# Will this change to a Trainium2 kernel pass its check?

The kernel runs 3 model parts in a row (fnetl, yuan, dsdec) on the 8 cores of one Trainium2 chip. It is written with Tile and Bass and kept as a source tree under src/, which a build step joins into one file. The check builds it, runs it in the instruction-level simulator with the race detector on, and compares the outputs with a reference. The source before the change passes.

## The change

~~~diff
--- a/src/common/exchange.py
+++ b/src/common/exchange.py
@@ -12,6 +12,8 @@
     return Part(src, dst, dict(repeat="R p f -> S p R f"))
 def scatter(src, dst):
     return Part(src, dst, dict(rearrange="R p S f -> S p R f"))
+def scatter_tokens(src, dst):
+    return Part(src, dst, dict(rearrange="R (S b) c -> S (b R) c"))
 def scatter_rows(src, dst):
     return Part(src, dst, dict(rearrange="R (S h) c -> S R h c"))
 def to_root(src, dst, slot):
--- a/src/common/plan.py
+++ b/src/common/plan.py
@@ -31,7 +31,6 @@
     "COS2": ("K", 2400, (128, 320), bf),
     "SIN2": ("K", 3040, (128, 320), bf),
     "M3": ("K", 3680, (128, 128), bf),
-    "M3S": ("K", 3936, (128, 64), bf),
     "STAT": ("K", 4064, (128, 64), f32),
     "LNR": ("K", 4320, (128, 160), f32),
     "GCR": ("K", 4960, (3, 512), bf),
@@ -125,8 +124,9 @@
     "HID3": ("W9", 1344, (128, 6, 24), bf),
     "Y2R0": ("W11", 0, (128, 1024), bf),
     "Y2R1": ("W11", 2048, (128, 1024), bf),
-    "QS": ("W13", 0, (128, 8, 36), bf),
-    "GQ": ("W13", 576, (128, 8, 36), bf),
+    "QS": ("OUT", 0, (24, 1224), bf),
+    "GQ": ("OUT", 2464, (24, 1224), bf),
+    "KT": ("W13", 0, (128, 3), bf),
     "GC": ("OUT", 6144, (24, 2, 512), bf),
     "GCT": ("W13", 1152, (128, 2, 4, 24), bf),
     "QB": ("W13", 1920, (128, 4, 24), bf),
--- a/src/dsdec/config.py
+++ b/src/dsdec/config.py
@@ -7,7 +7,8 @@
 HID = 5472 // 8
 FT = [(128 * m, min(128, HID - 128 * m)) for m in range(6)]
 SCALE = 0.072168784
-ROW = 36
+HEAD_ROW = LATENT + TURNED
+ROW = 2 * HEAD_ROW + DOWN
 ALL = ("core_a", "core_b", "hbm")
 SPEC = {
     "dsdec_w_q": (None, ALL),
--- a/src/dsdec/new_token.py
+++ b/src/dsdec/new_token.py
@@ -1,21 +1,34 @@
 from concourse import mybir
 from src.common.layout import cols
-from src.dsdec.config import DOWN, KC, LATENT, MINE
+from src.dsdec.config import B, DOWN, HEAD_ROW, KC, LATENT, MINE
 ACTF, ALU, BF = mybir.ActivationFunctionType, mybir.AluOpType, mybir.dt.bfloat16
-def latent_row(kit, rows_bank):
+FIRST = 7 * DOWN
+def latent_row(kit, first_bank, rest_bank):
     nc, a, pe, act, dve = kit.nc, kit.arena, kit.pe, kit.act, kit.dve
-    rows = a.bank(rows_bank, 576, rows=MINE, dtype=BF)
+    down = a["GQ"][:, 2 * HEAD_ROW :]
+    first, rest = a.bank(first_bank, FIRST, rows=MINE), a.bank(rest_bank, DOWN, rows=MINE)
     for r in range(8):
-        ins = nc.tensor.transpose(rows[:, DOWN * r : DOWN * r + DOWN], a["GQ"][:DOWN, r, 30:33], a["CB"][:DOWN, :DOWN])
+        out = first[:, DOWN * r : DOWN * r + DOWN] if r < 7 else rest
+        ins = nc.tensor.matmul(out, a["CB"][:B, r:B:8], down, start=True, stop=True)
     pe.hold(nc.scalar, pe.tick(ins))
-    total, log, rate = (a["STAT"][:MINE, 48 + j : 49 + j] for j in range(3))
-    act.tick(nc.scalar.activation(a["DR"][:MINE, :LATENT], rows[:, :LATENT], ACTF.Square, accum_out=total))
-    act.chain()
-    act.tick(nc.scalar.activation(log, total, ACTF.Ln, bias=a["EPS"][:MINE], scale=1.0 / LATENT))
+    total, log, rate = a["STAT"][:MINE, 48:50], a["STAT"][:MINE, 50:51], a["STAT"][:MINE, 51:52]
+    pieces = ((slice(0, FIRST), first), (slice(FIRST, LATENT), rest[:, : LATENT - FIRST]))
+    for j, (at, piece) in enumerate(pieces):
+        act.tick(nc.scalar.activation(a["DR"][:MINE, at], piece, ACTF.Square, accum_out=total[:, j : j + 1]))
+    act.hold(nc.vector)
+    dve.hold(nc.scalar, dve.tick(nc.vector.tensor_reduce(rate, total, mybir.AxisListType.X, ALU.add)))
+    act.tick(nc.scalar.activation(log, rate, ACTF.Ln, bias=a["EPS"][:MINE], scale=1.0 / LATENT))
     act.chain()
     act.hold(nc.vector, act.tick(nc.scalar.activation(rate, log, ACTF.Exp, scale=-0.5)))
-    lat = a["LNB"][:MINE, :]
-    return dve.tick(nc.vector.scalar_tensor_tensor(lat, rows[:, :LATENT], rate, a["GCR"][:, :], ALU.mult, ALU.mult))
+    for at, piece in pieces:
+        ins = nc.vector.scalar_tensor_tensor(a["LNB"][:MINE, at], piece, rate, a["GCR"][:, at], ALU.mult, ALU.mult)
+    return dve.tick(ins)
+def key_column(kit, bank):
+    nc, a, pe, dve = kit.nc, kit.arena, kit.pe, kit.dve
+    out = a.bank(bank, B, rows=64, dtype=BF)
+    key = a["GQ"][:, 2 * HEAD_ROW + DOWN - 64 :]
+    pe.hold(nc.vector, pe.tick(nc.tensor.transpose(out, key, a["CB"][:B, :B])))
+    return dve.tick(nc.vector.tensor_copy(a["KT"][:64, :], out[:, 7:B:8]))
 def turned(kit, made, turned_bank, key_bank):
     nc, a, pe, dve = kit.nc, kit.arena, kit.pe, kit.dve
     dve.hold(nc.tensor, made)
@@ -23,7 +36,7 @@
     for k in range(KC):
         nc.tensor.transpose(out[:, 4 * k : 4 * k + 3], a["LNB"][:MINE, cols(k)], a["CB"][:MINE, :MINE])
     key = a.bank(key_bank, MINE, rows=64)
-    ins = nc.tensor.matmul(key, a["M3S"][:DOWN, :], a["GQ"][:DOWN, 7, 30:33], start=True, stop=True)
+    ins = nc.tensor.matmul(key, a["M3"][:64, 0:64], a["KT"][:64, :], start=True, stop=True)
     pe.hold(nc.vector, pe.tick(ins))
     nc.vector.tensor_copy(a["LNT"][:, 0:KC, :], out.rearrange("p (k b) -> p k b", b=4)[:, :, 0:3])
     return dve.tick(nc.vector.tensor_copy(a["LNT"][:64, KC, :], key))
--- a/src/dsdec/stage_attend.py
+++ b/src/dsdec/stage_attend.py
@@ -1,9 +1,26 @@
 from concourse import mybir
 from src.common.constants import BLOCKS
 from src.dsdec import new_token
-from src.dsdec.config import KC, MINE, TILES
+from src.dsdec.config import B, HEAD_ROW, KC, MINE, TILES
 ACTF, ALU, AX, BF = mybir.ActivationFunctionType, mybir.AluOpType, mybir.AxisListType, mybir.dt.bfloat16
 ROWS = 96
+def place_queries(kit, banks):
+    nc, a, pe, act, dve = kit.nc, kit.arena, kit.pe, kit.act, kit.dve
+    out = []
+    for head in range(2):
+        turned = a.bank(banks[head], (KC + 1) * B, dtype=BF).rearrange("p (k t) -> p k t", t=B)
+        for k in range(KC + 1):
+            rows = 128 if k < KC else 64
+            first = HEAD_ROW * head + 128 * k
+            ins = nc.tensor.transpose(turned[:rows, k, :], a["GQ"][:, first : first + rows], a["CB"][:B, :B])
+        line, engine = (act, nc.scalar) if head else (dve, nc.vector)
+        copy = nc.scalar.copy if head else nc.vector.tensor_copy
+        pe.hold(engine, pe.tick(ins))
+        place = a["QP"][:, :, :, 0:16].rearrange("p k b (r h) -> p k b r h", h=2)[:, :, :, :, head]
+        copy(place[:, 0:KC], turned[:, 0:KC, :].rearrange("p k (b r) -> p k b r", b=MINE))
+        last = copy(place[:64, KC], turned[:64, KC, :].rearrange("p (b r) -> p b r", b=MINE))
+        out.append((line, line.tick(last)))
+    return out
 def scores(kit, half):
     nc, a = kit.nc, kit.arena
     cols = slice(512 * half, 512 * half + 512)
@@ -77,12 +94,12 @@
     nc, a, pe, act, dve = kit.nc, kit.arena, kit.pe, kit.act, kit.dve
     with kit.section("dsdec_attend") as s:
         kit.warm(s, 4, 1)
-        got = a["GQ"][:, :, 0:30].rearrange("p r (k h) -> p k r h", h=2)
-        queries = a["QP"][:, :, :, 0:16].rearrange("p k b (r h) -> p (k b) r h", h=2)
-        placed = dve.tick(nc.vector.tensor_copy(queries, got))
-        row = new_token.latent_row(kit, 5)
-        kit.stream.feed(until="WU3", after=(pe, pe.n))
-        dve.hold(nc.tensor, placed)
+        placed = place_queries(kit, (0, 1))
+        row = new_token.latent_row(kit, 5, 6)
+        new_token.key_column(kit, 7)
+        kit.stream.feed(until="WD3", after=(pe, pe.n))
+        for line, count in placed:
+            line.hold(nc.tensor, count)
         counts = [scores(kit, 0)]
         turned = new_token.turned(kit, row, 7, 3)
         counts.append(scores(kit, 1))
@@ -94,8 +111,8 @@
         act.tick(nc.scalar.mul(a["CTX"][:ROWS, :], a.bank(6, 512, rows=ROWS), rate))
         s.ends(act, a["CTX"])
         s.last()
-        s.ends(pe, *a.get("QP", "LATT", "ROTT", "GQ", "CB", "LNB", "M3S", "LNT", "PR", "PD", "PRT", "LAT"))
-        s.ends(act, *a.get("DR", "STAT", "EPS", "PR", "PRT"))
-        s.ends(dve, *a.get("GQ", "QP", "LNB", "GCR", "LNT", "STAT", "PR", "PD", "PRT", "CB"))
+        s.ends(pe, *a.get("QP", "LATT", "ROTT", "GQ", "CB", "LNB", "M3", "KT", "LNT", "PR", "PD", "PRT", "LAT"))
+        s.ends(act, *a.get("QP", "DR", "STAT", "EPS", "PR", "PRT"))
+        s.ends(dve, *a.get("QP", "KT", "LNB", "GCR", "LNT", "STAT", "PR", "PD", "PRT", "CB"))
         s.ends_all(pe, act, dve)
 
--- a/src/dsdec/stage_cache.py
+++ b/src/dsdec/stage_cache.py
@@ -1,7 +1,6 @@
 from concourse import mybir
 from src.common.constants import IDENT, TURN_D
 from src.common.layout import cols
-from src.common.stream import Load
 from src.dsdec.config import KC, TILES
 ALU, BF = mybir.AluOpType, mybir.dt.bfloat16
 def turn_tiles(kit, banks, jobs):
@@ -22,24 +21,18 @@
 def prepare_weights(kit):
     nc, a, pe, act, dve = kit.nc, kit.arena, kit.pe, kit.act, kit.dve
     with kit.section("dsdec_prepare") as s:
-        nc.vector.memset(a["M3S"][:], 0.0)
         nc.vector.memset(a["QP"][:], 0.0)
-        dve.tick(nc.vector.memset(a["QS"][:], 0.0))
-        s.ends(dve, a["QS"])
         turn = nc.vector.tensor_scalar_mul(a["M3"][:64, 64:128], a["CB"][:64, TURN_D : TURN_D + 64], a["TURN3"][:64, 1:2])
         dve.tick(turn)
         dve.chain()
         m3, cos = a["M3"][:64, 0:64], a["TURN3"][:64, 0:1]
-        rotation = nc.vector.scalar_tensor_tensor(m3, a["CB"][:64, IDENT : IDENT + 64], cos, a["M3"][:64, 64:128], ALU.mult, ALU.add)
-        dve.hold(nc.scalar, dve.tick(rotation))
-        kit.stream.aside(nc.scalar, [Load("M3S", a["M3S"], a["M3S"][8:72, :], m3)])
-        s.at(kit.stream.side, kit.stream.side_count, (a["M3"],))
+        dve.tick(nc.vector.scalar_tensor_tensor(m3, a["CB"][:64, IDENT : IDENT + 64], cos, a["M3"][:64, 64:128], ALU.mult, ALU.add))
         jobs = [(a["WUKT"][:, h, :], [a["WUK"][:, k, 128 * h : 128 * h + 128] for k in range(KC)], 128) for h in range(2)]
         turn_tiles(kit, (0, 1, 2, 3), jobs + sequence_jobs(kit, 0))
         s.last()
         s.ends(pe, *a.get("WUK", "LAT", "ROT", "CB"))
         s.ends(act, *a.get("WUKT", "LATT", "ROTT"))
-        s.ends(dve, *a.get("WUKT", "LATT", "ROTT", "QP", "M3", "M3S", "TURN3"))
+        s.ends(dve, *a.get("WUKT", "LATT", "ROTT", "QP", "M3", "TURN3"))
         s.ends_all(pe, act, dve)
 def sequence_jobs(kit, b):
     a, jobs = kit.arena, []
--- a/src/dsdec/stage_enter.py
+++ b/src/dsdec/stage_enter.py
@@ -14,7 +14,7 @@
             x = a["X3T"][:, half * part : half * part + half, :]
             line.tick(copy(x, total.rearrange("p (m t) -> p m t", m=half)))
             s.ends(line, a["X3T"])
-        kit.stream.feed(16.5, after=(pe, pe.n))
+        kit.stream.feed(32.5, after=(pe, pe.n))
         s.last()
         s.ends(pe, a["CB"])
         s.ends_all(pe, act, dve)
--- a/src/dsdec/stage_ffn.py
+++ b/src/dsdec/stage_ffn.py
@@ -9,7 +9,6 @@
         ident, total = a["CB"][:, :128], a.bank(0, KD * B)
         nc.tensor.matmul(total, ident, a["X3T"][:], start=True, stop=False)
         kit.warm(s, 5, 4)
-        kit.stream.feed(until="WD3", after=(pe, pe.n))
         dve.tick(zero_tail(nc.vector, a["HID3"]))
         for r in range(8):
             ins = nc.tensor.matmul(total, ident, a["GO"][:, r, :], start=False, stop=r == 7)
@@ -42,7 +41,6 @@
             made = dve.tick(nc.vector.tensor_tensor(a["HID3"][:rows, m, :], a["SG3"][:rows, m, :], factor, MULT))
         s.ends(pe, a["H3T"])
         dve.hold(nc.tensor, made)
-        kit.stream.hold(nc.tensor, "WD3")
         for part in range(2):
             out = a.bank(3 + part, KD // 2 * B).rearrange("p (m t) -> p m t", m=KD // 2)
             for m in range(KD // 2):
--- a/src/dsdec/stage_queries.py
+++ b/src/dsdec/stage_queries.py
@@ -1,13 +1,7 @@
 from concourse import mybir
 from src.dsdec import small_norm
-from src.dsdec.config import B, DOWN, KC, KD, SCALE
+from src.dsdec.config import B, DOWN, HEAD_ROW, KD, LATENT, SCALE
 ACTF = mybir.ActivationFunctionType
-def contract(kit, out, weights, first, count, moving):
-    for k in range(KD):
-        ins = kit.nc.tensor.matmul(out, weights[:, k, first : first + count], moving[:, k, :], start=k == 0, stop=k == KD - 1)
-    return ins
-def by_owner(block, b=3):
-    return block.rearrange("p k (s b) -> p k s b", b=b)
 def run(kit):
     nc, a, pe, act, dve = kit.nc, kit.arena, kit.pe, kit.act, kit.dve
     with kit.section("dsdec_queries") as s:
@@ -16,31 +10,33 @@
         dve.hold(nc.tensor, small_norm.run(kit, x3, "dsdec_g_a", a.bank(7, B), squared=squared))
         heads = a.bank(0, 4 * B).rearrange("p (j t) -> p j t", j=4)
         for j, (first, count) in enumerate(((0, 128), (192, 128), (128, 64), (320, 64))):
-            ins = contract(kit, heads[:count, j, :], a["WQ3"], first, count, h)
+            for k in range(KD):
+                w = a["WQ3"][:, k, first : first + count]
+                ins = nc.tensor.matmul(heads[:count, j, :], w, h[:, k, :], start=k == 0, stop=k == KD - 1)
         pe.hold(nc.scalar, pe.tick(ins))
         nc.scalar.copy(a["QB"][:, 0:2, :], heads[:, 0:2, :])
         raw = act.tick(nc.scalar.copy(a["QB"][:64, 2:4, :], heads[:64, 2:4, :]))
-        down = a.bank(1, B, rows=DOWN)
-        pe.hold(nc.vector, pe.tick(contract(kit, down, a["WKV"], 0, DOWN, h)))
-        dve.tick(nc.vector.tensor_copy(a["QS"][:DOWN, :, 30:33], down.rearrange("p (s b) -> p s b", b=3)))
+        down = a.bank(1, DOWN, rows=B)
+        for k in range(KD):
+            ins = nc.tensor.matmul(down, h[:, k, :], a["WKV"][:, k, :], start=k == 0, stop=k == KD - 1)
+        pe.hold(nc.vector, pe.tick(ins))
+        row = a["QS"]
+        dve.tick(nc.vector.tensor_copy(row[:, 2 * HEAD_ROW :], down))
         act.hold(nc.tensor, raw)
         for head in range(2):
-            latent = a.bank(2 + head, KC * B).rearrange("p (k t) -> p k t", k=KC)
-            for k in range(KC):
-                ins = nc.tensor.matmul(latent[:, k, :], a["WUKT"][:, head, 128 * k : 128 * k + 128], a["QB"][:, head, :], start=True, stop=True)
+            latent = a.bank(2 + head, LATENT, rows=B)
+            ins = nc.tensor.matmul(latent, a["QB"][:, head, :], a["WUKT"][:, head, :], start=True, stop=True)
             line, engine = (dve, nc.vector) if head else (act, nc.scalar)
             scaled = nc.vector.tensor_scalar_mul if head else nc.scalar.mul
             pe.hold(engine, pe.tick(ins))
-            out = a["QS"][:, :, 0:24].rearrange("p s (k b h) -> p k s b h", k=KC, h=2)[:, :, :, :, head]
-            line.tick(scaled(out, by_owner(latent), SCALE))
-        turned = a.bank(4, 2 * B, rows=64).rearrange("p (h t) -> p h t", h=2)
+            line.tick(scaled(row[:, HEAD_ROW * head : HEAD_ROW * head + LATENT], latent, SCALE))
+        turned = a.bank(4, 128, rows=B).rearrange("p (h e) -> p h e", h=2)
         for head in range(2):
-            ins = nc.tensor.matmul(turned[:, head, :], a["M3"][:64, 0:64], a["QB"][:64, 2 + head, :], start=True, stop=True)
+            ins = nc.tensor.matmul(turned[:, head, :], a["QB"][:64, 2 + head, :], a["M3"][:64, 0:64], start=True, stop=True)
         pe.hold(nc.scalar, pe.tick(ins))
-        out = a["QS"][:64, :, 24:30].rearrange("p s (b h) -> p h s b", h=2)
-        act.tick(nc.scalar.mul(out, by_owner(turned), SCALE))
-        s.ends(act, a["QS"])
-        s.ends(dve, a["QS"])
+        act.tick(nc.scalar.mul(row[:, : 2 * HEAD_ROW].rearrange("p (h c) -> p h c", h=2)[:, :, LATENT:], turned, SCALE))
+        s.ends(act, row)
+        s.ends(dve, row)
         s.last()
         s.ends(pe, *a.get("SQ3", "ONES_B", "H3T", "WQ3", "WKV", "WUKT", "QB", "M3"))
         s.ends(act, *a.get("X3T", "SQ3", "LNR", "EPS", "QB"))
--- a/src/schedule.py
+++ b/src/schedule.py
@@ -1,5 +1,5 @@
 from concourse import mybir
-from src.common.exchange import gather, scatter, scatter_rows, to_root
+from src.common.exchange import gather, scatter, scatter_rows, scatter_tokens, to_root
 from src.common.kit import Kit
 from src.dsdec import config as dsdec_config
 from src.dsdec import loads as dsdec_loads
@@ -59,7 +59,7 @@
     stage_cache.turn_sequence(kit, 2)
     stage_enter.run(kit)
     stage_queries.run(kit)
-    send(scatter(a["QS"][:], a["GQ"][:]))
+    send(scatter_tokens(a["QS"][:], a["GQ"][:]))
     stage_finish.run(kit)
     stage_attend.run(kit)
     send(*(scatter_rows(a["CTX"][32 * b : 32 * b + 16, :], a["GC"][8 * b : 8 * b + 8]) for b in range(3)))
~~~

## Review

The FFN stage loses two lines for WD3. This read asks what guards WD3 there.

~~~text
$ cat -n src/dsdec/stage_ffn.py | sed -n '1,65p'
1	from concourse import mybir
2	from src.common.layout import cols, zero_tail
3	from src.dsdec import small_norm
4	from src.dsdec.config import B, FT, KD
5	ACTF, MULT = mybir.ActivationFunctionType, mybir.AluOpType.mult
6	def run(kit):
7	    nc, a, pe, act, dve = kit.nc, kit.arena, kit.pe, kit.act, kit.dve
8	    with kit.section("dsdec_ffn") as s:
9	        ident, total = a["CB"][:, :128], a.bank(0, KD * B)
10	        nc.tensor.matmul(total, ident, a["X3T"][:], start=True, stop=False)
11	        kit.warm(s, 5, 4)
12	        kit.stream.feed(until="WD3", after=(pe, pe.n))
13	        dve.tick(zero_tail(nc.vector, a["HID3"]))
14	        for r in range(8):
15	            ins = nc.tensor.matmul(total, ident, a["GO"][:, r, :], start=False, stop=r == 7)
16	        x4 = total.rearrange("p (m t) -> p m t", m=KD)
17	        pe.hold(nc.scalar, pe.tick(ins))
18	        squared = act.tick(nc.scalar.activation(a["SQ3"][:], x4, ACTF.Square))
19	        act.hold(nc.vector, squared)
20	        dve.tick(nc.vector.tensor_copy(a["X4"][:], x4))
21	        dve.chain()
22	        dve.hold(nc.tensor, small_norm.run(kit, a["X4"][:], "dsdec_g_m", a.bank(7, B), squared=squared))
23	        nc.scalar.preload_act_table(ACTF.Silu)
24	        pe.hold(nc.sync)
25	        gate, up = (a.bank(bank, len(FT) * B).rearrange("p (m t) -> p m t", m=len(FT)) for bank in (1, 2))
26	        for m, (first, count) in enumerate(FT):
27	            up_from = 64 if count <= 64 else 0
28	            outs = (gate[:count, m, :], "WG3"), (up[up_from : up_from + count, m, :], "WU3")
29	            for k in range(KD):
30	                for out, name in outs:
31	                    ins = nc.tensor.matmul(out, a[name][:, k, first : first + count], a["H3T"][:, k, :], start=k == 0, stop=k == KD - 1)
32	        full = pe.tick(ins)
33	        pe.hold(nc.scalar, full)
34	        pe.hold(nc.vector, full)
35	        dve.chain()
36	        tail = FT[5][1]
37	        parts = ((128, 0, slice(0, 5)), (tail, 64, slice(5, 6)))
38	        for rows, up_from, m in parts:
39	            gated = act.tick(nc.scalar.activation(a["SG3"][:rows, m, :], gate[:rows, m, :], ACTF.Silu))
40	            act.hold(nc.vector, gated)
41	            factor = up[up_from : up_from + rows, m, :]
42	            made = dve.tick(nc.vector.tensor_tensor(a["HID3"][:rows, m, :], a["SG3"][:rows, m, :], factor, MULT))
43	        s.ends(pe, a["H3T"])
44	        dve.hold(nc.tensor, made)
45	        kit.stream.hold(nc.tensor, "WD3")
46	        for part in range(2):
47	            out = a.bank(3 + part, KD // 2 * B).rearrange("p (m t) -> p m t", m=KD // 2)
48	            for m in range(KD // 2):
49	                for k in range(len(FT)):
50	                    w = a["WDN"][:, k, cols(KD // 2 * part + m)]
51	                    ins = nc.tensor.matmul(out[:, m, :], w, a["HID3"][:, k, :], start=k == 0, stop=k == len(FT) - 1)
52	            line, engine = (act, nc.scalar) if part else (dve, nc.vector)
53	            copy = nc.scalar.copy if part else nc.vector.tensor_copy
54	            pe.hold(engine, pe.tick(ins))
55	            line.tick(copy(a[f"FS{part}"][:], out))
56	            s.ends(line, a[f"FS{part}"])
57	        s.last()
58	        s.ends(pe, *a.get("X3T", "GO", "CB", "SQ3", "ONES_B", "WG3", "WU3", "HID3", "WDN"))
59	        s.ends(act, *a.get("SQ3", "LNR", "EPS", "SG3"))
60	        s.ends(dve, *a.get("X4", "HT3", "H3T", "LNR", "VECB", "SG3", "HID3"))
61	        s.ends_all(pe, act, dve)
~~~

The guard on WD3 also rests on how feed and hold work. This read asks how the stream queues loads, counts them and makes an engine wait.

~~~text
$ cat -n src/common/stream.py | sed -n '1,80p'
1	from collections import namedtuple
2	RING = 12
3	Load = namedtuple("Load", "key target dst src")
4	Ticket = namedtuple("Ticket", "section sem value")
5	def kilobytes(load):
6	    return load.dst.free_nbytes() / 1024
7	class Stream:
8	    def __init__(self, tc):
9	        self.nc = tc.nc
10	        self.sems = [tc.alloc_semaphore(f"stream_{i}") for i in range(RING)]
11	        self.counts = [0] * RING
12	        self.turn = 0
13	        self.section = None
14	        self.pending, self.tickets = [], {}
15	        self.side, self.side_count = tc.alloc_semaphore("stream_side"), 0
16	    def enter(self, section):
17	        self.section, self.counts, self.side_count = section, [0] * RING, 0
18	    def plan(self, *lists):
19	        for loads in lists:
20	            self.pending += loads
21	    def feed(self, size=None, *, until=None, after=None):
22	        if after:
23	            after[0].hold(self.nc.sync, after[1])
24	        if until:
25	            size = sum(map(kilobytes, self.pending[: 1 + max(i for i, x in enumerate(self.pending) if x.key == until)]))
26	        while self.pending and size >= kilobytes(self.pending[0]) - 0.01:
27	            load = self.pending.pop(0)
28	            size -= kilobytes(load)
29	            self.start(load)
30	    def aside(self, engine, loads):
31	        for load in loads:
32	            engine.dma_start(load.dst, load.src).then_inc(self.side, 16)
33	        self.side_count += 16 * len(loads)
34	        for load in loads:
35	            self.section.at(self.side, self.side_count, (load.target,))
36	            self.tickets[load.key] = [Ticket(self.section, self.side, self.side_count)]
37	    def start(self, load):
38	        engine = self.nc.sync
39	        i = self.turn % RING
40	        self.turn += 1
41	        if self.counts[i]:
42	            engine.wait_ge(self.sems[i], self.counts[i])
43	        engine.dma_start(load.dst, load.src).then_inc(self.sems[i], 16)
44	        self.counts[i] += 16
45	        self.section.at(self.sems[i], self.counts[i], (load.target,))
46	        self.tickets.setdefault(load.key, []).append(Ticket(self.section, self.sems[i], self.counts[i]))
47	    def hold(self, engine, *keys):
48	        for ticket in (t for key in keys for t in self.tickets[key]):
49	            if ticket.section is self.section:
50	                engine.wait_ge(ticket.sem, ticket.value)
~~~

The meaning of hold, tick, chain and section is not in the lines read so far. This read asks where each of them comes from.

~~~text
$ cat -n src/common/kit.py | sed -n '1,80p'
1	from src.common.arena import Arena
2	from src.common.exchange import Exchange
3	from src.common.lines import Line
4	from src.common.section import Section
5	from src.common.stream import Stream
6	class Kit:
7	    def __init__(self, tc, ins, outs):
8	        self.tc, self.nc, self.ins, self.outs = tc, tc.nc, ins, outs
9	        nc = tc.nc
10	        self.pe = Line(tc, nc.tensor, "pe")
11	        self.act = Line(tc, nc.scalar, "act")
12	        self.dve = Line(tc, nc.vector, "dve")
13	        self.pool = Line(tc, nc.gpsimd, "pool")
14	        self.lines = (self.pe, self.act, self.dve, self.pool)
15	        self.arena = Arena(nc)
16	        self.stream = Stream(tc)
17	        self.exchange = Exchange(tc)
18	    def section(self, name):
19	        return Section(self, name)
20	    def warm(self, s, bank, microseconds):
21	        nc, zero = self.nc, self.arena["ZERO"]
22	        for _ in range(round(microseconds / 0.11)):
23	            ins = nc.tensor.matmul(self.arena.bank(bank, 256), zero[:, :128], zero[:], start=True, stop=True)
24	        self.pe.tick(ins)
25	        s.ends(self.pe, zero)
~~~

The stream lines 47 to 50 wait only for tickets of the running section, and WD3 loaded in another section gets no wait from hold. This read asks what a section does for loads and tiles at its end.

~~~text
$ cat -n src/common/section.py | sed -n '1,80p'
1	class Section:
2	    def __init__(self, kit, name):
3	        self.kit, self.done = kit, {}
4	        self.guard = kit.tc.tile_critical(name=name, done=self.done)
5	    def __enter__(self):
6	        for line in self.kit.lines:
7	            line.n = 0
8	        self.kit.arena.touched.clear()
9	        self.kit.arena.used.clear()
10	        self.kit.stream.enter(self)
11	        self.guard.__enter__()
12	        return self
13	    def ends(self, line, *tensors):
14	        self.at(line.sem, line.n, tensors)
15	    def ends_all(self, *lines):
16	        for line in lines:
17	            self.ends(line, *(self.kit.arena.banks[i] for i in sorted(self.kit.arena.touched)))
18	    def at(self, sem, value, tensors):
19	        self.done.setdefault((sem, value), []).extend(t[:] for t in tensors)
20	    def last(self):
21	        for line in self.kit.lines:
22	            if line.n:
23	                line.chain()
24	                line.tick(line.engine.nop())
25	                self.at(line.sem, line.n, ())
26	    def __exit__(self, *exc):
27	        listed = {t.name for tensors in self.done.values() for t in tensors}
28	        missing = {name for name in self.kit.arena.used if self.kit.arena.placed[name].name not in listed}
29	        assert exc[0] or not missing, f"done= leaves out {sorted(missing)}: the section would drain"
30	        for line in self.kit.lines:
31	            assert exc[0] or not line.n or (line.sem, line.n) in self.done, "last() is missing"
32	        return self.guard.__exit__(*exc)
~~~

The kit lines name Line in src/common/lines.py, whose hold without a count is used by the new latent_row. This read asks which count hold waits for by default and what chain does.

~~~text
$ cat -n src/common/lines.py | sed -n '1,60p'
1	class Line:
2	    def __init__(self, tc, engine, name):
3	        self.engine = engine
4	        self.sem = tc.alloc_semaphore(f"line_{name}")
5	        self.n = 0
6	    def tick(self, instruction):
7	        instruction.then_inc(self.sem, 1)
8	        self.n += 1
9	        return self.n
10	    def hold(self, engine, count=None):
11	        engine.wait_ge(self.sem, self.n if count is None else count)
12	    def chain(self):
13	        self.engine.wait_ge(self.sem, self.n)
~~~

The banks used on the attend side are still open. This read asks which banks, STAT columns and waits the scores and later steps of stage_attend use after latent_row.

~~~text
$ cat -n src/dsdec/stage_attend.py | sed -n '1,80p'
1	from concourse import mybir
2	from src.common.constants import BLOCKS
3	from src.dsdec import new_token
4	from src.dsdec.config import KC, MINE, TILES
5	ACTF, ALU, AX, BF = mybir.ActivationFunctionType, mybir.AluOpType, mybir.AxisListType, mybir.dt.bfloat16
6	ROWS = 96
7	def scores(kit, half):
8	    nc, a = kit.nc, kit.arena
9	    cols = slice(512 * half, 512 * half + 512)
10	    for k in range(KC + 1):
11	        for b in range(MINE):
12	            q, keys = (a["QP"][:, k, b, :], a["LATT"][:, k, b, cols]) if k < KC else (a["QP"][:64, k, b, :], a["ROTT"][:64, b, cols])
13	            out = a.bank(half, 512)[32 * b : 32 * b + 32, :]
14	            ins = nc.tensor.matmul(out, q, keys, start=k == 0, stop=k == KC)
15	    return kit.pe.tick(ins)
16	def new_score(kit):
17	    nc, a, pe = kit.nc, kit.arena, kit.pe
18	    for b in range(MINE):
19	        for k in range(KC + 1):
20	            rows = 128 if k < KC else 64
21	            out = a.bank(2, 1)[32 * b : 32 * b + 32, :]
22	            ins = nc.tensor.matmul(out, a["QP"][:rows, k, b, :], a["LNT"][:rows, k, b : b + 1], start=k == 0, stop=k == KC)
23	    return pe.tick(ins)
24	def softmax(kit, counts):
25	    nc, a, pe, act, dve = kit.nc, kit.arena, kit.pe, kit.act, kit.dve
26	    stat = a["STAT"]
27	    top, total = stat[:ROWS, 16:19], stat[:ROWS, 24:27]
28	    low, whole, rate = (stat[:ROWS, 32 + j : 33 + j] for j in range(3))
29	    banks = [a.bank(0, 512, rows=ROWS), a.bank(1, 512, rows=ROWS), a.bank(2, 1, rows=ROWS)]
30	    for i, bank in enumerate(banks):
31	        pe.hold(nc.vector, counts[i])
32	        dve.tick(nc.vector.tensor_reduce(top[:, i : i + 1], bank, AX.X, ALU.max))
33	    dve.chain()
34	    dve.hold(nc.scalar, dve.tick(nc.vector.tensor_reduce(low, top, AX.X, ALU.max, negate=True)))
35	    done = []
36	    for i, bank in enumerate(banks):
37	        cols = slice(512 * i, 512 * i + 512) if i < 2 else slice(1024, 1025)
38	        ins = nc.scalar.activation(a["PR"][:ROWS, cols], bank, ACTF.Exp, bias=low, accum_out=total[:, i : i + 1])
39	        done.append(act.tick(ins))
40	    act.hold(nc.vector, done[2])
41	    dve.tick(nc.vector.tensor_reduce(whole, total, AX.X, ALU.add))
42	    dve.chain()
43	    dve.tick(nc.vector.reciprocal(rate, whole))
44	    fresh = dve.tick(nc.vector.tensor_scalar_mul(a["PD"][:ROWS, :], a["CB"][:ROWS, BLOCKS : BLOCKS + 3], a["PR"][:ROWS, 1024:1025]))
45	    return done, fresh, rate
46	def context(kit, done, fresh):
47	    nc, a, pe, act, dve = kit.nc, kit.arena, kit.pe, kit.act, kit.dve
48	    ident, prt = a["CB"], a["PRT"]
49	    moved = []
50	    for half in range(2):
51	        act.hold(nc.tensor, done[half])
52	        turned = a.bank(3 + half, 4 * ROWS, dtype=BF)
53	        for t in range(4):
54	            at = 128 * (4 * half + t)
55	            ins = nc.tensor.transpose(turned[:, ROWS * t : ROWS * t + ROWS], a["PR"][:ROWS, at : at + 128], ident[:ROWS, :ROWS])
56	        line, engine = (act, nc.scalar) if half else (dve, nc.vector)
57	        copy = nc.scalar.copy if half else nc.vector.tensor_copy
58	        pe.hold(engine, pe.tick(ins))
59	        moved.append((line, line.tick(copy(prt[:, 4 * half : 4 * half + 4, :].rearrange("p t r -> p (t r)"), turned))))
60	    dve.hold(nc.tensor, fresh)
61	    last = a.bank(5, ROWS, rows=MINE, dtype=BF)
62	    pe.hold(nc.vector, pe.tick(nc.tensor.transpose(last, a["PD"][:ROWS, :], ident[:ROWS, :ROWS])))
63	    moved.append((dve, dve.tick(nc.vector.tensor_copy(prt[:MINE, TILES, :], last))))
64	    for t in range(TILES + 1):
65	        if t % 4 == 0:
66	            line, count = moved[t // 4]
67	            line.hold(nc.tensor, count)
68	        for b in range(MINE):
69	            out = a.bank(6, 512)[32 * b : 32 * b + 32, :]
70	            if t < TILES:
71	                p, lat = prt[:, t, 32 * b : 32 * b + 32], a["LAT"][:, b, t, :]
72	            else:
73	                p, lat = prt[:MINE, t, 32 * b : 32 * b + 32], a["LNB"][:MINE, :]
74	            ins = nc.tensor.matmul(out, p, lat, start=t == 0, stop=t == TILES)
75	    return pe.tick(ins)
76	def run(kit):
77	    nc, a, pe, act, dve = kit.nc, kit.arena, kit.pe, kit.act, kit.dve
78	    with kit.section("dsdec_attend") as s:
79	        kit.warm(s, 4, 1)
80	        got = a["GQ"][:, :, 0:30].rearrange("p r (k h) -> p k r h", h=2)
~~~

stage_attend uses banks 0 to 6 in the printed lines. Hazards: key_column's tick is dropped while turned waits for row; WDN may lose its wait. The arrangement of bank 7 in the old turned was not printed in full by the diff. This read asks which waits the tensor engine has in turned before it writes bank 7 and reads the key operand.

~~~text
$ cat -n src/dsdec/new_token.py | sed -n '1,30p'
1	from concourse import mybir
2	from src.common.layout import cols
3	from src.dsdec.config import DOWN, KC, LATENT, MINE
4	ACTF, ALU, BF = mybir.ActivationFunctionType, mybir.AluOpType, mybir.dt.bfloat16
5	def latent_row(kit, rows_bank):
6	    nc, a, pe, act, dve = kit.nc, kit.arena, kit.pe, kit.act, kit.dve
7	    rows = a.bank(rows_bank, 576, rows=MINE, dtype=BF)
8	    for r in range(8):
9	        ins = nc.tensor.transpose(rows[:, DOWN * r : DOWN * r + DOWN], a["GQ"][:DOWN, r, 30:33], a["CB"][:DOWN, :DOWN])
10	    pe.hold(nc.scalar, pe.tick(ins))
11	    total, log, rate = (a["STAT"][:MINE, 48 + j : 49 + j] for j in range(3))
12	    act.tick(nc.scalar.activation(a["DR"][:MINE, :LATENT], rows[:, :LATENT], ACTF.Square, accum_out=total))
13	    act.chain()
14	    act.tick(nc.scalar.activation(log, total, ACTF.Ln, bias=a["EPS"][:MINE], scale=1.0 / LATENT))
15	    act.chain()
16	    act.hold(nc.vector, act.tick(nc.scalar.activation(rate, log, ACTF.Exp, scale=-0.5)))
17	    lat = a["LNB"][:MINE, :]
18	    return dve.tick(nc.vector.scalar_tensor_tensor(lat, rows[:, :LATENT], rate, a["GCR"][:, :], ALU.mult, ALU.mult))
19	def turned(kit, made, turned_bank, key_bank):
20	    nc, a, pe, dve = kit.nc, kit.arena, kit.pe, kit.dve
21	    dve.hold(nc.tensor, made)
22	    out = a.bank(turned_bank, 4 * KC, dtype=BF)
23	    for k in range(KC):
24	        nc.tensor.transpose(out[:, 4 * k : 4 * k + 3], a["LNB"][:MINE, cols(k)], a["CB"][:MINE, :MINE])
25	    key = a.bank(key_bank, MINE, rows=64)
26	    ins = nc.tensor.matmul(key, a["M3S"][:DOWN, :], a["GQ"][:DOWN, 7, 30:33], start=True, stop=True)
27	    pe.hold(nc.vector, pe.tick(ins))
28	    nc.vector.tensor_copy(a["LNT"][:, 0:KC, :], out.rearrange("p (k b) -> p k b", b=4)[:, :, 0:3])
29	    return dve.tick(nc.vector.tensor_copy(a["LNT"][:64, KC, :], key))
~~~

The printed attend lines stopped at 80. This read asks which waits stand between the queries and turned, and which tiles the section ends with.

~~~text
$ cat -n src/dsdec/stage_attend.py | sed -n '76,102p'
76	def run(kit):
77	    nc, a, pe, act, dve = kit.nc, kit.arena, kit.pe, kit.act, kit.dve
78	    with kit.section("dsdec_attend") as s:
79	        kit.warm(s, 4, 1)
80	        got = a["GQ"][:, :, 0:30].rearrange("p r (k h) -> p k r h", h=2)
81	        queries = a["QP"][:, :, :, 0:16].rearrange("p k b (r h) -> p (k b) r h", h=2)
82	        placed = dve.tick(nc.vector.tensor_copy(queries, got))
83	        row = new_token.latent_row(kit, 5)
84	        kit.stream.feed(until="WU3", after=(pe, pe.n))
85	        dve.hold(nc.tensor, placed)
86	        counts = [scores(kit, 0)]
87	        turned = new_token.turned(kit, row, 7, 3)
88	        counts.append(scores(kit, 1))
89	        dve.hold(nc.tensor, turned)
90	        counts.append(new_score(kit))
91	        done, fresh, rate = softmax(kit, counts)
92	        pe.hold(nc.scalar, context(kit, done, fresh))
93	        dve.hold(nc.scalar)
94	        act.tick(nc.scalar.mul(a["CTX"][:ROWS, :], a.bank(6, 512, rows=ROWS), rate))
95	        s.ends(act, a["CTX"])
96	        s.last()
97	        s.ends(pe, *a.get("QP", "LATT", "ROTT", "GQ", "CB", "LNB", "M3S", "LNT", "PR", "PD", "PRT", "LAT"))
98	        s.ends(act, *a.get("DR", "STAT", "EPS", "PR", "PRT"))
99	        s.ends(dve, *a.get("GQ", "QP", "LNB", "GCR", "LNT", "STAT", "PR", "PD", "PRT", "CB"))
100	        s.ends_all(pe, act, dve)
~~~

turned waits at line 21 for row alone, then writes bank 7, and key_column's DVE copy has the next count, so no printed wait covers it. A page may explain how the detector judges two accesses. This grep asks which lines of the docs speak of races.

~~~text
$ grep -rnE '[Rr]ace (detector|condition)|data race|semaphore race|races' docs
(library or docs, not printed)
~~~

How Tile orders a critical section against tiles on the same bytes is still open. This grep asks where the Tile page speaks of done, shared_outs and overlapping addresses.

~~~text
$ grep -rnE 'shared_outs|done=|alloc_sbuf_tensor_at|entry barrier' docs/trainium-docs/programming-models/02-tile.md
(library or docs, not printed)
~~~

The Tile page grep pointed to docs/trainium-docs/programming-models/02-tile.md lines 147 to 160 on critical sections with done. This read asks whether Tile orders aliases and unfinished loads at the section edges.

~~~text
$ cat -n docs/trainium-docs/programming-models/02-tile.md | sed -n '136,166p'
(library or docs, not printed)
~~~

The last read stopped at line 166 of the Tile page, the heading of the part on what is left to the kernel. This read asks what that part says of waits inside a body.

~~~text
$ cat -n docs/trainium-docs/programming-models/02-tile.md | sed -n '166,200p'
(library or docs, not printed)
~~~

The Tile page says that the kernel itself must order instructions inside a section. What a lower wait proves stays open. Does the check report the race on bank 7 or KT in dsdec_attend?

## Verdict

1. The change moves QS and GQ into OUT as token rows, loads WD3 in attend, and adds key_column, a DVE copy from bank 7 to KT.
2. Before, turned's key matmul read M3S and GQ (new_token.py 26), both finished before the section, so the wait on row (line 21) sufficed for LNB.
3. Now latent_row's last DVE tick is row, and key_column ticks the next count. run drops that result. turned still waits for row alone, then transposes into bank 7 and multiplies from KT. lines.py 11 waits until the semaphore has reached the given count, and no longer. The query counts are earlier, feed holds sync, and scores(kit, 0) waits for nothing. So the copy's read of bank 7 and its write of KT are unordered with the tensor engine. This weighs most and fires. That the detector credits only the awaited count is likely, not read.
4. WD3: stream.py 49 makes hold skip another section's loads, but line 45 lists WDN and the section edge orders it. The WD3 point is closed.
5. OUT: QS and GQ are disjoint (0 to 2448, 2464 to 4912).
6. Banks 5 and 6 are rewritten in context after the wait on row. This point is closed.
7. Result: data race in dsdec_attend.

Forecast: data race.

## The check

~~~text
tile_stack_fnetl_yuan_dsdec.py: 41 modules, 1797 lines
E   concourse.bass_interp.WorkerRaceCondition: Worker process crashed during simulation: 2 (exit code 1), 3 (exit code 1), 4 (exit code 1), 5 (exit code 1), 6 (exit code 1), 7 (exit code 1), 8 (exit code 1)
E   Worker 2 raised bass_rust.PsumBankConflict: PSUM bank conflict (core 1): DVE READ(bank7) and the earlier PE WRITE(bank7) both use PSUM bank 7, partitions 0-31, and nothing orders them: the earlier instruction is PE instruction #1462 and engine DVE is only synchronized with PE instructions through #1445. Two engines may not access one 2048-byte PSUM bank within the same 32-partition quadrant at the same time, reads included and whether or not their bytes overlap (here partitions 0-127 on PE and 0-63 on DVE): the bank is one single-ported RAM per partition and the hardware does not arbitrate. On trn2 the NEFF runs to completion and NRT reports TRAINIUM_NC_ERROR_TYPE_PSUM_COLLISION (NRT_EXEC_COMPLETED_WITH_ERR, code 1004), a colliding read can return corrupted data and a colliding Activation or DVE write is mostly dropped; measured for every pairing of a PE write, an Activation read or write and a DVE read or write in one block, clean across quadrants and across banks. Order the two with a semaphore wait, or put them on different banks. (neuron-cc's scheduler fences such pairs, in a
E   Prior Instruction I-2934 :  PE Matmult out=[dt.bfloat16@bank7_set+4:[[1024, 128], [1, 3]]] in=[dt.bfloat16@timed_kernel/CB_167_set:[[640, 3], [1, 3]], dt.bfloat16@timed_kernel/LNB_2901_set+128:[[512, 3], [1, 128]]] start_tensor_calc=True stop_tensor_calc=True is_transpose=True tile_size=(32, 128) tile_position=(0, 0)  layer=timed_kernel
E   Current Instruction I-2907 : DVE TensorCopy wait:S[line_pe]>=149 out=[dt.bfloat16@timed_kernel/KT_2906_set:[[3, 64], [1, 3]]] in=[dt.bfloat16@bank7_set+7:[[1024, 64], [8, 3]]]  update:S[line_dve]++1 layer=timed_kernel
E   Prior WRITE AP: PhysicalAccessPattern(ap=[[1024, 128], [1, 1]], offset=7, dtype=dt.bfloat16, dynamic_ap_info=None, memref='bank7', memsetref='bank7_set', shape_register=None, bass_ap=None)
E   Current READ AP: PhysicalAccessPattern(ap=[[1024, 64], [8, 3]], offset=7, dtype=dt.bfloat16, dynamic_ap_info=None, memref='bank7', memsetref='bank7_set', shape_register=None, bass_ap=None)
E   Prior Instruction Traceback:
E     File "test_sim_stack_fnetl_yuan_dsdec.py", line 1161, in test_tile_stack_fnetl_yuan_dsdec
E       _rtest()
E     File "test_sim_stack_fnetl_yuan_dsdec.py", line 867, in test_tile_stack_fnetl_yuan_dsdec
E       _ret = tile_stack_fnetl_yuan_dsdec_kernel(tc, ins, outs)
E     File "src/main.py:5, in tile_stack_fnetl_yuan_dsdec_kernel
E       schedule__run(tc, ins, outs)
E     File "src/schedule.py:26, in schedule__run
E       schedule__dsdec(kit)
E     File "src/schedule.py:64, in schedule__dsdec
E       dsdec_stage_attend__run(kit)
E     File "src/dsdec/stage_attend.py:104, in dsdec_stage_attend__run
E       turned = dsdec_new_token__turned(kit, row, 7, 3)
E     File "src/dsdec/new_token.py:37, in dsdec_new_token__turned
E       nc.tensor.transpose(out[:, 4 * k : 4 * k + 3], a["LNB"][:dsdec_config__MINE, common_layout__cols(k)], a["CB"][:dsdec_config__MINE, :dsdec_config__MINE])
E   Current Instruction Traceback:
E     File "test_sim_stack_fnetl_yuan_dsdec.py", line 1161, in test_tile_stack_fnetl_yuan_dsdec
E       _rtest()
E     File "test_sim_stack_fnetl_yuan_dsdec.py", line 867, in test_tile_stack_fnetl_yuan_dsdec
E       _ret = tile_stack_fnetl_yuan_dsdec_kernel(tc, ins, outs)
E     File "src/main.py:5, in tile_stack_fnetl_yuan_dsdec_kernel
E       schedule__run(tc, ins, outs)
E     File "src/schedule.py:26, in schedule__run
E       schedule__dsdec(kit)
E     File "src/schedule.py:64, in schedule__dsdec
E       dsdec_stage_attend__run(kit)
E     File "src/dsdec/stage_attend.py:99, in dsdec_stage_attend__run
E       dsdec_new_token__key_column(kit, 7)
E     File "src/dsdec/new_token.py:31, in dsdec_new_token__key_column
E       return dve.tick(nc.vector.tensor_copy(a["KT"][:64, :], out[:, 7:dsdec_config__B:8]))
E   (The other workers' errors are in this exception's `raised`, and on stderr.)
1 failed
~~~

## Finding the cause

The check answered yes: it reports PsumBankConflict on bank 7 between turned's transpose (new_token.py 37) and key_column's DVE copy (line 31). This read asks how the changed stage_attend orders key_column, the score matmuls and turned.

~~~text
$ cat -n src/dsdec/stage_attend.py | sed -n '92,118p'
92	    return pe.tick(ins)
93	def run(kit):
94	    nc, a, pe, act, dve = kit.nc, kit.arena, kit.pe, kit.act, kit.dve
95	    with kit.section("dsdec_attend") as s:
96	        kit.warm(s, 4, 1)
97	        placed = place_queries(kit, (0, 1))
98	        row = new_token.latent_row(kit, 5, 6)
99	        new_token.key_column(kit, 7)
100	        kit.stream.feed(until="WD3", after=(pe, pe.n))
101	        for line, count in placed:
102	            line.hold(nc.tensor, count)
103	        counts = [scores(kit, 0)]
104	        turned = new_token.turned(kit, row, 7, 3)
105	        counts.append(scores(kit, 1))
106	        dve.hold(nc.tensor, turned)
107	        counts.append(new_score(kit))
108	        done, fresh, rate = softmax(kit, counts)
109	        pe.hold(nc.scalar, context(kit, done, fresh))
110	        dve.hold(nc.scalar)
111	        act.tick(nc.scalar.mul(a["CTX"][:ROWS, :], a.bank(6, 512, rows=ROWS), rate))
112	        s.ends(act, a["CTX"])
113	        s.last()
114	        s.ends(pe, *a.get("QP", "LATT", "ROTT", "GQ", "CB", "LNB", "M3", "KT", "LNT", "PR", "PD", "PRT", "LAT"))
115	        s.ends(act, *a.get("QP", "DR", "STAT", "EPS", "PR", "PRT"))
116	        s.ends(dve, *a.get("QP", "KT", "LNB", "GCR", "LNT", "STAT", "PR", "PD", "PRT", "CB"))
117	        s.ends_all(pe, act, dve)
~~~

The workers may have raised different errors, and only worker 2 is printed. This grep asks which races, banks and tiles check.log names.

~~~text
$ grep -rnE 'raised |PSUM bank conflict|Prior Instruction I-|Current Instruction I-' check.log
422:E   Worker 2 raised bass_rust.PsumBankConflict: PSUM bank conflict (core 1): DVE READ(bank7) and the earlier PE WRITE(bank7) both use PSUM bank 7, partitions 0-31, and nothing orders them: the earlier instruction is PE instruction #1462 and engine DVE is only synchronized with PE instructions through #1445. Two eng
424:E   Prior Instruction I-2934 :  PE Matmult out=[dt.bfloat16@bank7_set+4:[[1024, 128], [1, 3]]] in=[dt.bfloat16@timed_kernel/CB_167_set:[[640, 3], [1, 3]], dt.bfloat16@timed_kernel/LNB_2901_set+128:[[512, 3], [1, 128]]] start_tensor_calc=True stop_tensor_calc=True is_transpose=True tile_size=(32, 128) tile_position=
425:E   Current Instruction I-2907 : DVE TensorCopy wait:S[line_pe]>=149 out=[dt.bfloat16@timed_kernel/KT_2906_set:[[3, 64], [1, 3]]] in=[dt.bfloat16@bank7_set+7:[[1024, 64], [8, 3]]]  update:S[line_dve]++1 layer=timed_kernel
~~~

The message names lines 31 and 37 of new_token.py in the changed tree. This read asks which ticks and waits stand in latent_row, key_column and turned, so that the count to wait for can be settled.

~~~text
$ cat -n src/dsdec/new_token.py | sed -n '1,43p'
1	from concourse import mybir
2	from src.common.layout import cols
3	from src.dsdec.config import B, DOWN, HEAD_ROW, KC, LATENT, MINE
4	ACTF, ALU, BF = mybir.ActivationFunctionType, mybir.AluOpType, mybir.dt.bfloat16
5	FIRST = 7 * DOWN
6	def latent_row(kit, first_bank, rest_bank):
7	    nc, a, pe, act, dve = kit.nc, kit.arena, kit.pe, kit.act, kit.dve
8	    down = a["GQ"][:, 2 * HEAD_ROW :]
9	    first, rest = a.bank(first_bank, FIRST, rows=MINE), a.bank(rest_bank, DOWN, rows=MINE)
10	    for r in range(8):
11	        out = first[:, DOWN * r : DOWN * r + DOWN] if r < 7 else rest
12	        ins = nc.tensor.matmul(out, a["CB"][:B, r:B:8], down, start=True, stop=True)
13	    pe.hold(nc.scalar, pe.tick(ins))
14	    total, log, rate = a["STAT"][:MINE, 48:50], a["STAT"][:MINE, 50:51], a["STAT"][:MINE, 51:52]
15	    pieces = ((slice(0, FIRST), first), (slice(FIRST, LATENT), rest[:, : LATENT - FIRST]))
16	    for j, (at, piece) in enumerate(pieces):
17	        act.tick(nc.scalar.activation(a["DR"][:MINE, at], piece, ACTF.Square, accum_out=total[:, j : j + 1]))
18	    act.hold(nc.vector)
19	    dve.hold(nc.scalar, dve.tick(nc.vector.tensor_reduce(rate, total, mybir.AxisListType.X, ALU.add)))
20	    act.tick(nc.scalar.activation(log, rate, ACTF.Ln, bias=a["EPS"][:MINE], scale=1.0 / LATENT))
21	    act.chain()
22	    act.hold(nc.vector, act.tick(nc.scalar.activation(rate, log, ACTF.Exp, scale=-0.5)))
23	    for at, piece in pieces:
24	        ins = nc.vector.scalar_tensor_tensor(a["LNB"][:MINE, at], piece, rate, a["GCR"][:, at], ALU.mult, ALU.mult)
25	    return dve.tick(ins)
26	def key_column(kit, bank):
27	    nc, a, pe, dve = kit.nc, kit.arena, kit.pe, kit.dve
28	    out = a.bank(bank, B, rows=64, dtype=BF)
29	    key = a["GQ"][:, 2 * HEAD_ROW + DOWN - 64 :]
30	    pe.hold(nc.vector, pe.tick(nc.tensor.transpose(out, key, a["CB"][:B, :B])))
31	    return dve.tick(nc.vector.tensor_copy(a["KT"][:64, :], out[:, 7:B:8]))
32	def turned(kit, made, turned_bank, key_bank):
33	    nc, a, pe, dve = kit.nc, kit.arena, kit.pe, kit.dve
34	    dve.hold(nc.tensor, made)
35	    out = a.bank(turned_bank, 4 * KC, dtype=BF)
36	    for k in range(KC):
37	        nc.tensor.transpose(out[:, 4 * k : 4 * k + 3], a["LNB"][:MINE, cols(k)], a["CB"][:MINE, :MINE])
38	    key = a.bank(key_bank, MINE, rows=64)
39	    ins = nc.tensor.matmul(key, a["M3"][:64, 0:64], a["KT"][:64, :], start=True, stop=True)
40	    pe.hold(nc.vector, pe.tick(ins))
41	    nc.vector.tensor_copy(a["LNT"][:, 0:KC, :], out.rearrange("p (k b) -> p k b", b=4)[:, :, 0:3])
42	    return dve.tick(nc.vector.tensor_copy(a["LNT"][:64, KC, :], key))
~~~

Seven workers crashed, the one printed message (worker 2) names the pair on bank 7, and stage_attend.py 99 drops the count that key_column returns while line 104 passes row. Does the check pass once turned waits for key_column's count?

The message is a PsumBankConflict on bank 7: key_column's copy into KT (new_token.py 31) reads the bank that turned's transposes (line 37) write, and nothing orders them. In latent_row the last tensor operation on DVE ticks line_dve and its count is returned as row (line 25). key_column then ticks the next count (line 31), and stage_attend.py 99, a line that the change adds, drops it. Line 104 passes row, so line 34 makes the tensor engine wait for one increment too few. It can then write bank 7 before DVE has read the key from it, and line 39 can read KT before it is written. key_column's count is the later one on the same counter, so waiting for it covers LNB, KT and bank 7.

~~~diff
--- a/src/dsdec/stage_attend.py
+++ b/src/dsdec/stage_attend.py
@@ -95,13 +95,13 @@
     with kit.section("dsdec_attend") as s:
         kit.warm(s, 4, 1)
         placed = place_queries(kit, (0, 1))
-        row = new_token.latent_row(kit, 5, 6)
-        new_token.key_column(kit, 7)
+        new_token.latent_row(kit, 5, 6)
+        made = new_token.key_column(kit, 7)
         kit.stream.feed(until="WD3", after=(pe, pe.n))
         for line, count in placed:
             line.hold(nc.tensor, count)
         counts = [scores(kit, 0)]
-        turned = new_token.turned(kit, row, 7, 3)
+        turned = new_token.turned(kit, made, 7, 3)
         counts.append(scores(kit, 1))
         dve.hold(nc.tensor, turned)
         counts.append(new_score(kit))
~~~

The bank 7 conflict should go away, since the tensor engine then waits for the KT copy, which follows the LNB writes on DVE. The check likely passes; the exchange form with merged b and R and the reuse of OUT are the remaining places where a later error could show.

~~~text
tile_stack_fnetl_yuan_dsdec.py: 41 modules, 1797 lines
Relative error of output 0 in the simulator: 2.731e-03
Relative error of output 1 in the simulator: 6.265e-03
Relative error of output 2 in the simulator: 7.225e-03
1 passed
~~~

The fix was run again with one part left out at a time (lines of the changed kernel):
- src/dsdec/stage_attend.py:98: needed; without it: E   NameError: name 'made' is not defined
- src/dsdec/stage_attend.py:104: needed; without it: E   NameError: name 'row' is not defined

## Why

In src/dsdec/new_token.py, DVE copies the key from PSUM bank 7 to KT and ticks line_dve once after the count returned as row. stage_attend.py 99 dropped that later count and line 104 passed row, so turned's transposes could write bank 7 with the copy unordered. Worker 2 raised PsumBankConflict for this pair; the message says that the bytes need not overlap. Passing key_column's count to turned made the check pass. The key matmul's read of KT lacked the same wait; no printed message names that read and the patch orders both, so the runs do not isolate it.

In these runs turned held when its DVE wait covered the section's earlier DVE accesses to its operands and bank 7, and failed when a DVE copy from bank 7 had a later count.

Read before the verdict: src/dsdec/stage_ffn.py:1-65, src/common/stream.py:1-80, src/common/kit.py:1-80, src/common/section.py:1-80, src/common/lines.py:1-60, src/dsdec/stage_attend.py:1-80, src/dsdec/new_token.py:1-30, src/dsdec/stage_attend.py:76-102, docs/trainium-docs/programming-models/02-tile.md:136-166, docs/trainium-docs/programming-models/02-tile.md:166-200.
